# Will this change to a Trainium2 kernel pass its check?

The kernel runs 3 model parts in a row (pe, gru, lumina) on the 8 cores of one Trainium2 chip. It is written with Tile and Bass and kept as a source tree under src/, which a build step joins into one file. The check builds it, runs it in the instruction-level simulator with the race detector on, and compares the outputs with a reference. The source before the change passes.

## The change

~~~diff
--- a/src/gru/layer.py
+++ b/src/gru/layer.py
@@ -27,5 +27,5 @@
     steps.run(k, g, entry.spread, entry.last, between)
     tables.use(k, tables.ATTENTION)
     late = output.rows(k, g, 4, 2, 0, [(k.dve, g.mul_n[5])], sb.g_y1[:, 1])
-    return g, late, lambda: output.rows(k, g, 0, 4, 2, [(k.act, g.sig_z[5])], sb.g_y1[:, 0])
+    return g, late, lambda: output.rows(k, g, 0, 4, 3, [], sb.g_y1[:, 0])
 
--- a/src/gru/plan.py
+++ b/src/gru/plan.py
@@ -5,20 +5,20 @@
 ROWS = (
     ("g_w_in", W0, (P, 6, 2304), BF, "down", "gru"),
     ("g_w_back", W0 + 27648, (P, 6, 2304), BF, "down", "gru"),
-    ("g_w_o", W0 + 55296, (P, 6, 768), BF, "down", "gru_out"),
+    ("g_w_o", W0 + 55296, (P, 6, 768), BF, "down", "l_wo"),
     ("g_h", G0, (P, 2, 192), F32, "down", "gru"),
     ("g_hb", G0 + 1536, (P, 192), BF, "down", "gru"),
     ("g_hT", G0 + 1920, (P, 6, 7, 32), BF, "down", "gru_out"),
     ("g_xT", G0 + 4608, (P, 6, 6, 32), BF, "down", "gru_out"),
     ("g_b_in", G0 + 6912, (1, 2304), BF, "down", "gru"),
-    ("g_b_o", G0 + 11520, (1, 768), BF, "down", "gru_out"),
+    ("g_b_o", G0 + 11520, (1, 768), BF, "down", "l_wo"),
     ("g_r", A0 + 25856, (P, 192), F32, "gru", "gru"),
     ("g_z", A0 + 26624, (P, 192), F32, "gru", "gru"),
     ("g_xn", A0 + 34688, (P, 2, 192), F32, "gru", "gru"),
     ("g_u", A0 + 28160, (P, 192), F32, "gru", "gru"),
     ("g_t", A0 + 28928, (P, 192), F32, "gru", "gru"),
     ("g_n", A0 + 29696, (P, 192), F32, "gru", "gru"),
-    ("g_hC", A0 + 33536, (P, 6, 6, 16), BF, "gru", "gru_out"),
-    ("g_y1", A0 + 30464, (P, 2, 768), BF, "gru", "l_in"),
+    ("g_hC", A0 + 33536, (P, 6, 6, 16), BF, "gru", "l_wo"),
+    ("g_y1", A0 + 30464, (P, 2, 768), BF, "gru", "l_wo"),
 )
 
--- a/src/lumina/layer.py
+++ b/src/lumina/layer.py
@@ -1,7 +1,7 @@
 from src.common import tables
 from src.common.warm import warm
 from src.lumina import attention, enter, load, mlp, mod, output, project
-BANK_SPARE = 7
+BANK_SPARE = 2
 def prefetch_early(k):
     for key, out, in_ in load.projection_weights(k):
         k.stream.push(key, out, in_, [(k.pe, k.up_done[7])])
@@ -14,8 +14,7 @@
         self.batch, self.mark = enter.load_angles(k), None
     def make(self, k):
         self.mark = enter.tables(k, self.batch)
-def heads(k, angles):
-    ones = enter.blank(k)
+def heads(k, angles, ones):
     warm(k, BANK_SPARE, 8)
     h = enter.spread(k, mod.gains(k))
     turns, v = project.run(k, h, angles, ones)
--- a/src/lumina/mlp.py
+++ b/src/lumina/mlp.py
@@ -23,8 +23,9 @@
         k.dve.after(k.act, silu[j])
         hid[j] = k.dve.mark(nc.vector.tensor_mul(sb.l_hid[:, j], sb.l_sg[:, j % 2], up))
     return hid
-def run(k, x2_mark, sent):
+def run(k, x2_mark):
     nc, sb = k.nc, k.sb
+    k.send_free = k.x.sent
     hid = hidden(k)
     k.stream.wait(k.pe, "l_down")
     spreads = []
@@ -35,7 +36,7 @@
         for j in range(HC):
             k.pe.after(k.dve, hid[j])
             inst = nc.tensor.matmul(ps, lhsT=sb.l_w_down[:, j, m * P : (m + 1) * P], rhs=sb.l_hid[:, j], start=(j == 0), stop=(j == HC - 1))
-        spreads.append(reduce.spread(k, m, ps, k.pe.mark(inst), sent))
+        spreads.append(reduce.spread(k, m, ps, k.pe.mark(inst)))
     reduce.exchange(k, "ff", spreads, "h2")
     ff, mark = reduce.total(k, "ff", BANK_SUM, [])
     gate = mod.vector(k, GATE_M, 0, KC).unsqueeze(2).broadcast_to([P, KC, OWN])
--- a/src/lumina/output.py
+++ b/src/lumina/output.py
@@ -18,7 +18,7 @@
             k.pe.after(*spreads[m - 4])
         nc.tensor.matmul(ps, lhsT=sb.l_w_o[:, 0, cols], rhs=sb.l_mix[:, 0], start=True, stop=False)
         mark = k.pe.mark(nc.tensor.matmul(ps, lhsT=sb.l_w_o[0:64, 1, cols], rhs=sb.l_mix[0:64, 1], start=False, stop=True))
-        spreads.append(reduce.spread(k, m, ps, mark, 0))
+        spreads.append(reduce.spread(k, m, ps, mark))
     reduce.exchange(k, "att", spreads, "nall")
 def finish(k, x_mark):
     nc, sb = k.nc, k.sb
--- a/src/lumina/plan.py
+++ b/src/lumina/plan.py
@@ -58,12 +58,10 @@
     ("l_y", V0 + 29696, (P, 12, 32), BF, "l_down", "end"),
     ("l_yn", V0 + 30464, (32, 1536), BF, "l_down", "end"),
 )
-HEADS_USE = (
-    "k_mats", "k_eps", "k_minus", "v_cols", "l_mod", "l_g1", "l_g2", "l_nall", "l_hT", "l_cosT", "l_sinT",
-    "l_sq", "l_rs", "l_ln", "l_qg", "l_t1", "l_t2", "l_qa", "l_ka", "l_va", "l_PT", "l_lnr", "l_rl", "l_m2", "l_mix", "l_send", "l_recv", "l_w_qkv",
-    "l_w_o", "l_w_gate", "l_w_up", "l_w_down",
+MIDDLE_USE = (
+    "k_mats", "k_eps", "pe_y0", "g_w_o", "g_hC", "g_b_o", "g_y1", "l_mod", "l_g2", "l_recv", "l_x2", "l_xT", "l_x2b", "l_c", "l_sq2", "l_rstd",
+    "l_h2", "l_h2all",
 )
-MIDDLE_USE = ("k_mats", "k_eps", "l_mod", "l_g2", "l_recv", "l_x2", "l_xT", "l_x2b", "l_c", "l_sq2", "l_rstd", "l_h2", "l_h2all")
 TAIL_USE = (
     "k_mats", "l_mod", "l_recv", "l_x2", "l_h2all", "l_w_gate", "l_w_up", "l_w_down", "l_sg", "l_hid", "l_send", "l_c2", "l_y", "l_yn",
 )
--- a/src/lumina/reduce.py
+++ b/src/lumina/reduce.py
@@ -1,9 +1,9 @@
 from src.lumina.config import KC, OWN
-def spread(k, m, ps, mark, free):
+def spread(k, m, ps, mark):
     dst, src = k.sb.l_send[:, :, m], ps.rearrange("p (s t) -> p s t", t=OWN)
     line, copy = ((k.act, k.nc.scalar.copy), (k.dve, k.nc.vector.tensor_copy))[m % 2]
     line.after(k.pe, mark)
-    k.x.departed(line, free)
+    k.x.departed(line, k.send_free)
     return line, line.mark(copy(dst, src))
 def exchange(k, key, spreads, behind):
     for line, mark in spreads[-2:]:
--- a/src/main.py
+++ b/src/main.py
@@ -16,7 +16,7 @@
         self.pe, self.act, self.dve = Line(tc, nc.tensor, "pe"), Line(tc, nc.scalar, "act"), Line(tc, nc.vector, "dve")
         self.pool, self.sp = Line(tc, nc.gpsimd, "pool"), Line(tc, nc.sync, "sp")
         self.stream, self.x = Stream(tc, self.sp), Exchange(tc, nc)
-        self.up_done = {}
+        self.up_done, self.send_free = {}, 0
         self.sb = Arena(tc.nc, [*consts.ROWS, *vectors.ROWS, *pe_plan.ROWS, *gru_plan.ROWS, *lumina_plan.ROWS])
         consts.name_matrices(self.sb)
 def input_shard_spec():
--- a/src/pe/plan.py
+++ b/src/pe/plan.py
@@ -40,7 +40,7 @@
     ("pe_h2", A0 + 15360, (P, 8, 160), BF, "wo", "up"),
     ("pe_rstd", A0 + 17920, (P, 2, 160), F32, "wo", "wo"),
     ("pe_hid", A0 + 29184, (P, 32, 160), BF, "up", "down"),
-    ("pe_y0", A0 + 19200, (P, 8, 160), BF, "down", "gru_out"),
+    ("pe_y0", A0 + 19200, (P, 8, 160), BF, "down", "l_wo"),
     ("pe_y0n", A0 + 21760, (P, 2, 1024), BF, "down", "gru_out"),
 )
 
--- a/src/schedule.py
+++ b/src/schedule.py
@@ -18,26 +18,28 @@
         angles = lumina.Angles(k)
         g, late, early = gru.run(k, entry)
         x = enter.norm_and_send(k, g, late)
+        ones = enter.blank(k)
         wide, narrow = mlp.rows(k, y)
+        k.pe.after(k.dve, narrow)
+        angles.make(k)
         k.x.arrived(k.pool, "nall")
         y0.send(k, 0, 128, sb.pe_y0n[:, 0], (k.act, wide))
         y0.send(k, 128, 32, sb.pe_y0n[0:32, 1], (k.dve, narrow))
+        lumina.prefetch_late(k)
+        lumina.heads(k, angles.mark, ones)
+        y0.arrived(k, k.sp)
+    with passage(k, "middle", plan.MIDDLE_USE, (y1,)):
         y1.send(k, 64, 32, sb.g_y1[0:32, 1], (k.act, late))
-        y1.send(k, 0, 64, sb.g_y1[0:64, 0], (k.act, early()))
-        angles.make(k)
-    with passage(k, "heads", plan.HEADS_USE, (y0, y1)):
-        lumina.prefetch_late(k)
-        lumina.heads(k, angles.mark)
+        first = early()
+        y1.send(k, 0, 64, sb.g_y1[0:64, 0], (k.act, first))
+        k.pe.after(k.act, first)
+        x2 = lumina.middle(k, x)
         y1.arrived(k, k.sp)
-        y0.arrived(k, k.sp)
-    y1.store(k, k.outs[1], 6, 0)
-    with passage(k, "middle", plan.MIDDLE_USE):
-        x2 = lumina.middle(k, x)
-        sent = k.x.sent
         k.x.arrived(k.sp, "h2")
     y0.store(k, k.outs[0], 10, 0)
+    y1.store(k, k.outs[1], 6, 0)
     with passage(k, "tail", plan.TAIL_USE, (y2,)):
-        rows = mlp_of_lumina.run(k, x2, sent)
+        rows = mlp_of_lumina.run(k, x2)
         y2.send(k, 0, 32, sb.l_yn[:, :], *rows)
         k.x.departed(k.pool, k.x.sent)
         y2.arrived(k, k.sp)
~~~

## Review

No result has been printed yet; the change moves the early GRU output rows and the y1 sends into the middle passage, and the angle tables ahead of the y0 sends. This look asks how src/schedule.py orders the passages, sends and arrivals before the change.

~~~text
$ cat -n src/schedule.py | sed -n '1,60p'
1	from concourse import mybir
2	from src.common.results import Rows
3	from src.common.sections import passage, trunk
4	from src.gru import layer as gru
5	from src.lumina import enter, plan
6	from src.lumina import layer as lumina
7	from src.lumina import mlp as mlp_of_lumina
8	from src.pe import layer as pe
9	from src.pe import mlp
10	def run(k):
11	    with k.tc.manual_schedule(engines={mybir.EngineType.SP}):
12	        stages(k)
13	def stages(k):
14	    sb = k.sb
15	    y0, y1, y2 = Rows(k, "y0", 160, 1024), Rows(k, "y1", 96, 768), Rows(k, "y2", 32, 1536)
16	    with trunk(k, "trunk"):
17	        y, entry = pe.run(k)
18	        angles = lumina.Angles(k)
19	        g, late, early = gru.run(k, entry)
20	        x = enter.norm_and_send(k, g, late)
21	        wide, narrow = mlp.rows(k, y)
22	        k.x.arrived(k.pool, "nall")
23	        y0.send(k, 0, 128, sb.pe_y0n[:, 0], (k.act, wide))
24	        y0.send(k, 128, 32, sb.pe_y0n[0:32, 1], (k.dve, narrow))
25	        y1.send(k, 64, 32, sb.g_y1[0:32, 1], (k.act, late))
26	        y1.send(k, 0, 64, sb.g_y1[0:64, 0], (k.act, early()))
27	        angles.make(k)
28	    with passage(k, "heads", plan.HEADS_USE, (y0, y1)):
29	        lumina.prefetch_late(k)
30	        lumina.heads(k, angles.mark)
31	        y1.arrived(k, k.sp)
32	        y0.arrived(k, k.sp)
33	    y1.store(k, k.outs[1], 6, 0)
34	    with passage(k, "middle", plan.MIDDLE_USE):
35	        x2 = lumina.middle(k, x)
36	        sent = k.x.sent
37	        k.x.arrived(k.sp, "h2")
38	    y0.store(k, k.outs[0], 10, 0)
39	    with passage(k, "tail", plan.TAIL_USE, (y2,)):
40	        rows = mlp_of_lumina.run(k, x2, sent)
41	        y2.send(k, 0, 32, sb.l_yn[:, :], *rows)
42	        k.x.departed(k.pool, k.x.sent)
43	        y2.arrived(k, k.sp)
44	    y2.store(k, k.outs[2], 2, 0)
~~~

The result showed three passages after trunk, with early() and both y1 sends inside trunk before the change, and that passage and trunk come from src/common/sections.py. This look asks what a passage does with its list of tiles, its Rows tuple and the semaphores.

~~~text
$ cat -n src/common/sections.py | sed -n '1,80p'
1	from contextlib import contextmanager
2	def trunk(k, name):
3	    return k.tc.tile_critical(name=name)
4	@contextmanager
5	def passage(k, name, uses, rows=()):
6	    fin = k.tc.alloc_semaphore(f"fin_{name}")
7	    lines = (k.pe, k.act, k.dve, k.pool, k.sp)
8	    done = {(fin, len(lines)): k.sb.whole(uses)}
9	    done |= {(r.got, 1): [r.buf[:, :, :]] for r in rows}
10	    with k.tc.tile_critical(name=name, done=done):
11	        yield
12	        for line in lines:
13	            line.after(line, line.n)
14	            line.e.nop().then_inc(fin, 1)
~~~

The result showed that a passage ends with one fin increment per line and that each Rows in the tuple adds a done entry of its got semaphore with count 1. This look asks where the lumina tiles lie and over which stages, beside the GRU tiles now held until l_wo, and which tiles HEADS_USE and MIDDLE_USE name.

~~~text
$ cat -n src/lumina/plan.py | sed -n '1,69p'
1	from src.common.names import BF, F32, P
2	from src.pe.plan import A0
3	W0 = 68608
4	V0 = 4096
5	L0, L1 = A0, A0 + 29184 + 18048
6	ROWS = (
7	    ("l_w_qkv", W0, (P, 12, 576), BF, "down", "l_qkv"),
8	    ("l_w_o", W0 + 13824, (P, 2, 1536), BF, "down", "l_wo"),
9	    ("l_w_mod0", A0 + 29184, (P, 12, 640), BF, "wo", "wo"),
10	    ("l_w_mod3", A0 + 44544, (P, 12, 128), BF, "wo", "wo"),
11	    ("l_w_mod1", 4096, (P, 12, 256), BF, "att", "wo"),
12	    ("l_w_mod2", A0 + 20736, (P, 12, 128), BF, "wo", "wo"),
13	    ("l_w_gate", W0 + 47616, (P, 12, 512), BF, "gru", "l_ff"),
14	    ("l_w_up", W0 + 59904, (P, 12, 512), BF, "gru", "l_ff"),
15	    ("l_w_down", W0 + 72192, (P, 4, 1536), BF, "gru", "l_down"),
16	    ("l_silu", 3264, (P, 12), BF, "start", "wo"),
17	    ("l_modown", 3296, (P, 9), F32, "start", "gru"),
18	    ("l_mod", 3360, (P, 8, 9), F32, "start", "end"),
19	    ("l_g1", 3648, (P, 12), F32, "start", "end"),
20	    ("l_g2", 3712, (P, 12), F32, "start", "end"),
21	    ("l_th", 3776, (P, 12), F32, "start", "gru"),
22	    ("l_c0", 3872, (P, 12), F32, "start", "gru"),
23	    ("l_n", L0, (P, 768), BF, "l_in", "l_in"),
24	    ("l_nT", L0 + 1536, (P, 6, 32), BF, "l_in", "l_in"),
25	    ("l_nall", L0 + 7680, (P, 8, 6, 32), BF, "up", "l_in"),
26	    ("l_xT", L1, (P, 6, 32), BF, "l_in", "l_wo"),
27	    ("l_angx", W0 + 84480, (P, 8, 2, 32, 2), BF, "gru", "l_in"),
28	    ("l_angn", W0 + 86528, (P, 2, 2, 32), BF, "gru", "l_in"),
29	    ("l_cosT", W0 + 86784, (P, 256), BF, "gru", "l_qkv"),
30	    ("l_sinT", W0 + 87296, (P, 256), BF, "gru", "l_qkv"),
31	    ("l_recv", V0, (P, 8, 384), BF, "l_in", "l_down"),
32	    ("l_h2all", V0 + 6144, (P, 8, 12, 32), BF, "l_in", "l_ff"),
33	    ("l_hT", V0 + 12288, (P, 12, 256), BF, "l_in", "l_qkv"),
34	    ("l_sq", V0 + 18432, (P, 3, 256), BF, "l_qkv", "l_qkv"),
35	    ("l_rs", V0 + 19968, (P, 3, 256), F32, "l_qkv", "l_qkv"),
36	    ("l_ln", V0 + 23040, (P, 3, 256), F32, "l_qkv", "l_qkv"),
37	    ("l_qg", V0 + 26112, (P, 3, 256), BF, "l_qkv", "l_qkv"),
38	    ("l_t1", V0 + 27648, (P, 3, 256), BF, "l_qkv", "l_qkv"),
39	    ("l_t2", V0 + 29184, (P, 3, 256), BF, "l_qkv", "l_qkv"),
40	    ("l_qa", V0 + 30720, (P, 3, 256), BF, "l_in", "l_att"),
41	    ("l_ka", V0 + 32256, (P, 3, 256), BF, "l_in", "l_att"),
42	    ("l_va", V0 + 33792, (P, 2, 3, 128), BF, "l_in", "l_att"),
43	    ("l_PT", V0 + 35328, (P, 3, 2, 256), BF, "l_att", "l_att"),
44	    ("l_lnr", V0 + 38400, (P, 2, 256), F32, "l_att", "l_att"),
45	    ("l_rl", V0 + 40448, (P, 2, 256), F32, "l_att", "l_att"),
46	    ("l_m2", V0 + 42496, (P, 6), BF, "l_att", "l_att"),
47	    ("l_mix", V0 + 42528, (P, 2, 256), BF, "l_att", "l_wo"),
48	    ("l_send", V0 + 43552, (P, 8, 12, 32), BF, "l_wo", "l_down"),
49	    ("l_x2", V0 + 18432, (P, 12, 32), F32, "l_wo", "l_down"),
50	    ("l_x2b", V0 + 19968, (P, 12, 32), BF, "l_wo", "l_wo"),
51	    ("l_c", V0 + 20736, (P, 12, 32), F32, "l_wo", "l_wo"),
52	    ("l_sq2", V0 + 22272, (P, 12, 32), BF, "l_wo", "l_wo"),
53	    ("l_rstd", V0 + 23040, (P, 2, 32), F32, "l_wo", "l_wo"),
54	    ("l_h2", V0 + 23296, (P, 12, 32), BF, "l_wo", "l_wo"),
55	    ("l_hid", V0 + 24064, (P, 4, 256), BF, "l_ff", "l_down"),
56	    ("l_sg", V0 + 26112, (P, 2, 256), F32, "l_ff", "l_ff"),
57	    ("l_c2", V0 + 28160, (P, 12, 32), F32, "l_down", "l_down"),
58	    ("l_y", V0 + 29696, (P, 12, 32), BF, "l_down", "end"),
59	    ("l_yn", V0 + 30464, (32, 1536), BF, "l_down", "end"),
60	)
61	HEADS_USE = (
62	    "k_mats", "k_eps", "k_minus", "v_cols", "l_mod", "l_g1", "l_g2", "l_nall", "l_hT", "l_cosT", "l_sinT",
63	    "l_sq", "l_rs", "l_ln", "l_qg", "l_t1", "l_t2", "l_qa", "l_ka", "l_va", "l_PT", "l_lnr", "l_rl", "l_m2", "l_mix", "l_send", "l_recv", "l_w_qkv",
64	    "l_w_o", "l_w_gate", "l_w_up", "l_w_down",
65	)
66	MIDDLE_USE = ("k_mats", "k_eps", "l_mod", "l_g2", "l_recv", "l_x2", "l_xT", "l_x2b", "l_c", "l_sq2", "l_rstd", "l_h2", "l_h2all")
67	TAIL_USE = (
68	    "k_mats", "l_mod", "l_recv", "l_x2", "l_h2all", "l_w_gate", "l_w_up", "l_w_down", "l_sg", "l_hid", "l_send", "l_c2", "l_y", "l_yn",
69	)
~~~

This look asks at which offsets src/gru/plan.py sets W0 and G0 and which rows stand there before the change.

~~~text
$ cat -n src/gru/plan.py | sed -n '1,23p'
1	from src.common.names import BF, F32, P
2	from src.pe.plan import A0
3	W0 = 4096
4	G0 = A0 + 29184 + 10240
5	ROWS = (
6	    ("g_w_in", W0, (P, 6, 2304), BF, "down", "gru"),
7	    ("g_w_back", W0 + 27648, (P, 6, 2304), BF, "down", "gru"),
8	    ("g_w_o", W0 + 55296, (P, 6, 768), BF, "down", "gru_out"),
9	    ("g_h", G0, (P, 2, 192), F32, "down", "gru"),
10	    ("g_hb", G0 + 1536, (P, 192), BF, "down", "gru"),
11	    ("g_hT", G0 + 1920, (P, 6, 7, 32), BF, "down", "gru_out"),
12	    ("g_xT", G0 + 4608, (P, 6, 6, 32), BF, "down", "gru_out"),
13	    ("g_b_in", G0 + 6912, (1, 2304), BF, "down", "gru"),
14	    ("g_b_o", G0 + 11520, (1, 768), BF, "down", "gru_out"),
15	    ("g_r", A0 + 25856, (P, 192), F32, "gru", "gru"),
16	    ("g_z", A0 + 26624, (P, 192), F32, "gru", "gru"),
17	    ("g_xn", A0 + 34688, (P, 2, 192), F32, "gru", "gru"),
18	    ("g_u", A0 + 28160, (P, 192), F32, "gru", "gru"),
19	    ("g_t", A0 + 28928, (P, 192), F32, "gru", "gru"),
20	    ("g_n", A0 + 29696, (P, 192), F32, "gru", "gru"),
21	    ("g_hC", A0 + 33536, (P, 6, 6, 16), BF, "gru", "gru_out"),
22	    ("g_y1", A0 + 30464, (P, 2, 768), BF, "gru", "l_in"),
23	)
~~~

The plan lines answer the placement question for g_w_o: it ends at 4096+55296+9216=68608, where l_w_qkv starts. Candidate hazards: PSUM bank 3 and bank 2 reuse, lost act wait, send_free count. This look asks what output.rows does.

~~~text
$ cat -n src/gru/output.py | sed -n '1,21p'
1	from src.common.names import P
2	from src.gru.config import FIRST_BLOCK, KC, SEQ, UNITS
3	def rows(k, g, first, steps, bank, free, out):
4	    nc, sb = k.nc, k.sb
5	    n, x0 = steps * SEQ, SEQ * (FIRST_BLOCK + first)
6	    ps = sb.bank(bank, 2)[0:n]
7	    for line, mark in free:
8	        k.pe.after(line, mark)
9	    k.pe.after(k.dve, g.compact[first + steps - 1])
10	    for i in range(8):
11	        k.stream.wait(k.pe, f"g_w_o{i}")
12	    for at, width in ((0, 512), (512, 256)):
13	        cols = slice(at, at + width)
14	        for c in range(KC):
15	            lhs = sb.g_hC[:, c, first : first + steps].rearrange("p s b -> p (s b)")
16	            nc.tensor.matmul(ps[:, cols], lhsT=lhs, rhs=sb.g_w_o[:, c, cols], start=(c == 0), stop=False)
17	        for c in range(at // P, (at + width) // P):
18	            nc.tensor.matmul(ps[:, c * P : (c + 1) * P], lhsT=sb.pe_y0[:, c, x0 : x0 + n], rhs=sb.k_ident[:, :], start=False, stop=False)
19	        inst = nc.tensor.matmul(ps[:, cols], lhsT=sb.k_ones[0:1, 0:n], rhs=sb.g_b_o[:, cols], start=False, stop=True)
20	    k.act.after(k.pe, k.pe.mark(inst))
21	    return k.act.mark(nc.scalar.copy(out[0:n], ps[:, 0:UNITS]))
~~~

Lines 6 to 21 showed that early() now writes banks 3 and 4 and that act copies them. This look asks what src/lumina/enter.py does in blank, tables, spread and norm_and_send, and with which banks and waits.

~~~text
$ cat -n src/lumina/enter.py | sed -n '1,62p'
1	from src.common import consts, norm, rope
2	from src.common.lines import Batch
3	from src.common.names import ALU, P
4	from src.lumina import load, mod
5	from src.lumina.config import EPS, KC, SHIFT_A, XC
6	BANK_X, BANK_N, BANK_ANGLES = 5, 6, 7
7	def turn(k, rows, mark, bank, out, copier):
8	    ps = k.sb.bank_bf(bank)[:, 0 : XC * 32]
9	    k.pe.after(*mark)
10	    for c in range(XC):
11	        inst = k.nc.tensor.transpose(ps[:, c * 32 : (c + 1) * 32], rows[:, c * P : (c + 1) * P], k.sb.k_ident[0:32, 0:32])
12	    copier.after(k.pe, k.pe.mark(inst))
13	    copy = k.nc.scalar.copy if copier is k.act else k.nc.vector.tensor_copy
14	    return copier.mark(copy(out.rearrange("p c t -> p (c t)"), ps))
15	def norm_and_send(k, g, rows_mark):
16	    nc, sb = k.nc, k.sb
17	    y = sb.g_y1[0:32, 1]
18	    k.dve.after(k.act, rows_mark)
19	    for i in range(2):
20	        inst = nc.vector.bn_stats(sb.v_st[0:32, 0, i], y[:, 384 * i : 384 * i + 384])
21	    k.dve.chain(inst)
22	    stats = k.dve.mark(nc.vector.bn_aggr(sb.v_mv[0:32, 0], sb.v_st[0:32, 0].rearrange("p a b -> p (a b)")))
23	    rs = sb.v_rs[0:32, 0:1]
24	    k.pool.after(k.dve, stats)
25	    k.pool.chain(nc.gpsimd.tensor_scalar_add(rs, sb.v_mv[0:32, 0, 1:2], EPS))
26	    root = k.pool.mark(consts.inverse_root(k, rs, 1, 32))
27	    k.dve.after(k.pool, root)
28	    k.dve.after(k.dve, stats)
29	    n = k.dve.mark(nc.vector.tensor_scalar(out=sb.l_n[0:32, :], in0=y, scalar1=sb.v_mv[0:32, 0, 0:1], scalar2=rs, op0=ALU.subtract, op1=ALU.mult))
30	    k.pe.after(k.act, g.heads[6])
31	    k.pe.after(k.dve, g.tails[6])
32	    x = turn(k, y, (k.act, rows_mark), BANK_X, sb.l_xT[:, :, :], k.act)
33	    k.pool.after(k.dve, turn(k, sb.l_n[0:32, :], (k.dve, n), BANK_N, sb.l_nT[:, :, :], k.dve))
34	    k.x.gather("nall", sb.l_nall[:, :, :, :].rearrange("p r c t -> p r (c t)"), sb.l_nT[:, :, :].rearrange("p c t -> p (c t)"), (k.pool, "mod"))
35	    return x
36	def load_angles(k):
37	    batch = Batch(k.tc, "l_angles")
38	    k.pool.after(k.pe, k.down_done)
39	    load.angles(k, batch)
40	    return batch
41	def tables(k, batch):
42	    sb = k.sb
43	    batch.done(k.pool)
44	    angles = rope.Tables(sb.l_angx, BANK_ANGLES)
45	    angles.add(k, [(sb.l_angn[:, i], out[:, :].rearrange("p (c s b) -> p s c b", s=2, b=16)) for i, out in enumerate((sb.l_cosT, sb.l_sinT))])
46	    return angles.copied
47	def blank(k):
48	    nc, sb = k.nc, k.sb
49	    nc.vector.memset(sb.l_qa[64:128, :, :], 0.0)
50	    nc.vector.memset(sb.l_ka[64:128, :, :], 1.0)
51	    return k.dve.mark(nc.vector.memset(sb.l_va[:, :, :, :], 1.0))
52	def spread(k, gains):
53	    sb, marks = k.sb, []
54	    k.act.after(k.dve, gains)
55	    k.dve.after(k.dve, gains)
56	    for line in (k.dve, k.act):
57	        k.x.arrived(line, "nall")
58	    for c in range(KC):
59	        dst = sb.l_hT[:, c].rearrange("p (r t) -> p r t", t=32)
60	        line = (k.dve, k.act)[c % 2]
61	        marks.append((line, norm.affine(k, line, dst, sb.l_nall[:, :, c % XC], sb.l_g1[:, c : c + 1], mod.vector(k, SHIFT_A, c))))
62	    return marks
~~~

Blank writes l_qa, l_ka and l_va from 34816 after the dve turn, which waits on pe. The trunk takes no done, so y0.buf loses its got entry. This look asks where the docs explain tile_critical, its end barrier, and what a body's done entries do for later readers and writers.

~~~text
$ grep -rnE 'done=|tile_critical' docs
(library or docs, not printed)
~~~

The grep pointed to docs/trainium-docs/programming-models/02-tile.md lines 118 to 160. This look asks which tensors must be in done, what happens to a tensor left out, and how a body without done ends.

~~~text
$ cat -n docs/trainium-docs/programming-models/02-tile.md | sed -n '116,168p'
(library or docs, not printed)
~~~

Lines 118 to 160 showed that a body without done drains at exit and that middle waits for it at entry, so y0.store and early() follow the trunk. Heads loses that drain. This look asks which banks src/lumina/project.py writes first, and with which waits.

~~~text
$ cat -n src/lumina/project.py | sed -n '1,62p'
1	from src.common import norm, rope, vectors
2	from src.common.names import ACT, ALU, P
3	from src.lumina.config import KC, TILES, TOKENS
4	BANKS_MEAN, BANKS_V = (3, 4, 5), (6, 7)
5	LOADS = (("l_qkv0",), ("l_qkv1",), ("l_qkv2", "l_qkv3"))
6	def packs(sb):
7	    low, high = slice(0, 64), slice(64, 128)
8	    return (
9	        ("lumina_gq", [(low, sb.l_qa[0:64, 0]), (high, sb.l_qa[0:64, 1])]),
10	        ("lumina_gk", [(low, sb.l_ka[0:64, 0]), (high, sb.l_ka[0:64, 1])]),
11	        ("lumina_gqk", [(low, sb.l_qa[0:64, 2]), (high, sb.l_ka[0:64, 2])]),
12	    )
13	def product(k, i, h):
14	    nc, sb = k.nc, k.sb
15	    ps = sb.bank(i)[:, 0:TOKENS]
16	    for key in LOADS[i]:
17	        k.stream.wait(k.pe, key)
18	    for c in range(KC):
19	        k.pe.after(*h[c])
20	        inst = nc.tensor.matmul(ps, lhsT=sb.l_w_qkv[:, c, i * P : (i + 1) * P], rhs=sb.l_hT[:, c], start=(c == 0), stop=(c == KC - 1))
21	    raw = k.pe.mark(inst)
22	    k.act.after(k.pe, raw)
23	    return raw, k.act.mark(nc.scalar.activation(out=sb.l_sq[:, i], in_=ps, func=ACT.Square))
24	def head_norm(k, i, raw, square, gain):
25	    nc, sb = k.nc, k.sb
26	    ms = sb.bank(BANKS_MEAN[i])[:, 0:TOKENS]
27	    k.pe.after(k.act, square)
28	    mean = k.pe.mark(nc.tensor.matmul(ms, lhsT=sb.k_head[:, :], rhs=sb.l_sq[:, i], start=True, stop=True))
29	    m = norm.root(k, BANKS_MEAN[i], TOKENS, mean, 1, sb.k_eps[:, 1:2], sb.l_ln[:, i], sb.l_rs[:, i])
30	    k.dve.after(k.pe, raw)
31	    k.dve.after(k.act, m)
32	    return k.dve.mark(nc.vector.scalar_tensor_tensor(out=sb.l_qg[:, i], in0=sb.bank(i)[:, 0:TOKENS], scalar=vectors.col(k, gain), in1=sb.l_rs[:, i], op0=ALU.mult, op1=ALU.mult))
33	def values(k, t, h):
34	    nc, sb = k.nc, k.sb
35	    ps = sb.bank(BANKS_V[t])[:, 0:192]
36	    k.stream.wait(k.pe, "l_qkv4")
37	    for c in range(KC):
38	        inst = nc.tensor.matmul(ps, lhsT=sb.l_hT[:, c, t * P : (t + 1) * P], rhs=sb.l_w_qkv[:, c, 384:576], start=(c == 0), stop=(c == KC - 1))
39	    k.act.after(k.pe, k.pe.mark(inst))
40	    for head in range(3):
41	        at = 64 * (head % 2)
42	        inst = nc.scalar.copy(sb.l_va[:, t, head, at : at + 64], ps[:, 64 * head : 64 * head + 64])
43	    return k.act.mark(inst)
44	def run(k, h, tables, ones):
45	    sb = k.sb
46	    raws, squares, turns = {}, {}, {}
47	    plan = packs(sb)
48	    k.pe.after(k.act, tables)
49	    raws[0], squares[0] = product(k, 0, h)
50	    raws[1], squares[1] = product(k, 1, h)
51	    normed = {0: head_norm(k, 0, raws[0], squares[0], plan[0][0])}
52	    raws[2], squares[2] = product(k, 2, h)
53	    normed[1] = head_norm(k, 1, raws[1], squares[1], plan[1][0])
54	    k.act.after(k.dve, ones)
55	    values(k, 0, h)
56	    normed[2] = head_norm(k, 2, raws[2], squares[2], plan[2][0])
57	    for i in range(3):
58	        if i == 1:
59	            v = values(k, 1, h)
60	        k.dve.after(k.act, tables)
61	        turns[i] = rope.rotate(k, sb.l_qg[:, i], (k.dve, normed[i]), TOKENS, sb.l_cosT[:, :], sb.l_sinT[:, :], i, (k.dve, normed[i]), sb.l_t1[:, i], sb.l_t2[:, i], plan[i][1])
62	    return turns, v
~~~

Lines 48 to 59 showed that pe waits for the act angle mark before bank 0 and for spread marks before banks 1 to 7. This look asks which banks rows() in src/pe/mlp.py uses, which engines read them, and what wide and narrow cover.

~~~text
$ cat -n src/pe/mlp.py | sed -n '1,61p'
1	from src.common import vectors
2	from src.common.names import ACT, ALU, P
3	from src.pe.config import HIDDEN, KC, OWN
4	from src.pe.plan import DN_HEAD
5	HC = HIDDEN // P
6	BANKS = (0, 1, 2, 3, 6, 7, 4, 5)
7	BANKS_ROWS = (4, 7)
8	def up(k, ready, busy):
9	    nc, sb = k.nc, k.sb
10	    act = {}
11	    for line, mark in ready:
12	        k.pe.after(line, mark)
13	    for j in range(HC):
14	        ps = sb.bank(BANKS[j % 8])[:, 0:OWN]
15	        if j % 4 == 0:
16	            k.stream.wait(k.pe, f"w_up{j // 4}")
17	        k.pe.after(k.act, act.get(j - 8))
18	        k.pe.after(k.dve, busy[1] if BANKS[j % 8] == busy[0] else None)
19	        for c in range(KC):
20	            inst = nc.tensor.matmul(ps, lhsT=sb.w_up[:, j // 4, c, (j % 4) * P : (j % 4 + 1) * P], rhs=sb.pe_h2[:, c], start=(c == 0), stop=(c == KC - 1))
21	        k.act.after(k.pe, k.pe.mark(inst))
22	        act[j] = k.act.mark(nc.scalar.activation(out=sb.pe_hid[:, j], in_=ps, func=ACT.Gelu_apprx_tanh, bias=vectors.col(k, "pe_b_up", j), scale=1.0))
23	        if j % 4 == 3:
24	            k.up_done[j // 4] = k.pe.n
25	    bias = sb.v_bdls[:, :].unsqueeze(2).broadcast_to([P, KC, OWN])
26	    k.dve.after(*ready[0])
27	    return act, k.dve.mark(nc.vector.tensor_tensor(out=sb.pe_x2[:, :, :], in0=sb.pe_x2[:, :, :], in1=bias, op=ALU.add))
28	def down(k, act, x2_mark, follow):
29	    nc, sb = k.nc, k.sb
30	    y = {}
31	    for m in range(KC):
32	        ps = sb.bank(BANKS[m % 4])[:, 0:OWN]
33	        k.pe.after(k.act, act[24 + m % 4])
34	        k.pe.after(k.dve, y.get(m - 4))
35	        for j in range(HC):
36	            if m == 0:
37	                k.pe.after(k.act, act[j])
38	                if j % 4 == 0:
39	                    k.stream.wait(k.pe, f"w_dn{j // 4}")
40	            w = sb.w_dn[:, j] if j < DN_HEAD else sb.w_dn_tail[:, j - DN_HEAD]
41	            inst = nc.tensor.matmul(ps, lhsT=w[:, m * P : (m + 1) * P], rhs=sb.pe_hid[:, j], start=(j == 0), stop=(j == HC - 1))
42	        k.dve.after(k.pe, k.pe.mark(inst))
43	        k.dve.after(k.dve, x2_mark)
44	        y[m] = k.dve.mark(
45	            nc.vector.scalar_tensor_tensor(out=sb.pe_y0[:, m], in0=ps, scalar=vectors.col(k, "pe_ls_m", m), in1=sb.pe_x2[:, m], op0=ALU.mult, op1=ALU.add)
46	        )
47	        follow(m, y[m])
48	    k.down_done = k.pe.n
49	    return y
50	def rows(k, y):
51	    nc, sb = k.nc, k.sb
52	    a, b = sb.bank_bf(BANKS_ROWS[0]), sb.bank_bf(BANKS_ROWS[1])[0:32]
53	    for m in range(KC):
54	        k.pe.after(k.dve, y[m])
55	        nc.tensor.transpose(a[:, m * P : (m + 1) * P], sb.pe_y0[:, m, 0:P], sb.k_ident[:, :])
56	        inst = nc.tensor.transpose(b[:, m * P : (m + 1) * P], sb.pe_y0[:, m, P:OWN], sb.k_ident[:, :])
57	    turned = k.pe.mark(inst)
58	    k.act.after(k.pe, turned)
59	    k.dve.after(k.pe, turned)
60	    wide = k.act.mark(nc.scalar.copy(sb.pe_y0n[:, 0], a))
61	    return wide, k.dve.mark(nc.vector.tensor_copy(sb.pe_y0n[0:32, 1], b))
~~~

rows() answered: banks 4 and 7 are read by act and dve, covered by the tables mark and narrow. This look asks which banks each part of src claims, which lines call warm, and which lines wait for departed sends or reference the bank constants.

~~~text
$ grep -rnE 'BANK|bank\(|bank_bf\(|warm\(|departed\(|HEADS_USE|rope\.Tables' src
src/pe/first.py:16:    angles = rope.Tables(sb.pe_angx, project.BANK_SPARE)
src/pe/first.py:27:            norm.turn(k, n, t - 2, (0, 1), project.BANK_SPARE, IDLE.get(t, 0))
src/pe/norm.py:32:    ps = sb.bank_bf(bank).rearrange("p (k t) -> p k t", k=KC)
src/pe/norm.py:33:    warm(k, spare, idle)
src/pe/output.py:4:BANKS = (0, 1, 2, 3)
src/pe/output.py:5:BANKS_NORM = (4, 5)
src/pe/output.py:10:        ps = sb.bank_bf(banks[half])[:, 0 : 4 * OWN].rearrange("p (k t) -> p k t", k=4)
src/pe/output.py:34:        ps = sb.bank(BANKS[m % 4])[:, 0:OWN]
src/pe/output.py:48:        sb.k_eps[:, 0:1], BANKS_NORM, sb.pe_h2[:, :, :], lambda i: vectors.col(k, "pe_g_m", i), lambda i: vectors.col(k, "pe_b_m", i), idle,
src/pe/layer.py:39:    k.cols = vectors.turn(k, loads.late, project.BANK_SPARE)
src/pe/layer.py:42:    warm(k, 5, 12)
src/pe/layer.py:53:            warm(k, 6, 4)
src/pe/layer.py:56:            warm(k, 6, 4)
src/pe/layer.py:59:    act, x2_mark = mlp.up(k, h2, (mod.BANK, mod.send(k, k.mod, h2)))
src/pe/layer.py:62:        k.x.departed(line, k.x.sent)
src/pe/mlp.py:6:BANKS = (0, 1, 2, 3, 6, 7, 4, 5)
src/pe/mlp.py:7:BANKS_ROWS = (4, 7)
src/pe/mlp.py:14:        ps = sb.bank(BANKS[j % 8])[:, 0:OWN]
src/pe/mlp.py:18:        k.pe.after(k.dve, busy[1] if BANKS[j % 8] == busy[0] else None)
src/pe/mlp.py:32:        ps = sb.bank(BANKS[m % 4])[:, 0:OWN]
src/pe/mlp.py:52:    a, b = sb.bank_bf(BANKS_ROWS[0]), sb.bank_bf(BANKS_ROWS[1])[0:32]
src/pe/project.py:4:BANK_Q, BANK_K, BANKS_TURN, BANK_V, BANK_SPARE = 2, 3, (4, 5), 6, 7
src/pe/project.py:9:    ps, pv = sb.bank(BANK_Q), sb.bank(BANK_K)[:, 0:P]
src/pe/project.py:38:    for which, bank in enumerate((BANK_Q, BANK_K)):
src/pe/project.py:39:        ps = sb.bank(bank)[:, 0:n]
src/pe/project.py:44:    ps = sb.bank(BANK_V)[:, 0:n]
src/pe/project.py:53:    for which, bank in enumerate((BANK_Q, BANK_K)):
src/pe/project.py:58:            k.nc.scalar.activation(out=k.sb.pe_qb[:, which, 0:n], in_=k.sb.bank(bank)[:, 0:n], func=ACT.Identity, bias=k.sb.v_cqk[:, which : which + 1], scale=1.0)
src/pe/project.py:69:            k, sb.pe_qb[:, which, 0:n], (k.act, s.raw[i, which]), n, sb.pe_cosT[:, cols], sb.pe_sinT[:, cols], BANKS_TURN[which],
src/pe/project.py:75:    ps = sb.bank(BANK_V)[:, 0:n].rearrange("p (t f) -> p t f", f=P)
src/pe/attention.py:5:BANKS_MAX, BANKS_SCORE, BANKS_OUT = (0, 2), (4, 5), (6, 7)
src/pe/attention.py:11:        self.max_ring, self.score_ring = softmax.Pass(BANKS_MAX), softmax.Pass(BANKS_SCORE)
src/pe/attention.py:41:    s.weighed[j, h, t] = softmax.value_unit(k, sb.bank(BANKS_OUT[h])[:, 0:n], sb.pe_va[:, t, h * P : h * P + P], probs[:, t, 0:n], s.scored[job, t], t == 0, t == TILES - 1)
src/pe/attention.py:48:    k.act.chain(softmax.log(k, sb.pe_ln[mine, 0:n], sb.bank(BANKS_OUT[h])[sums, 0:n]))
src/pe/attention.py:54:    src = sb.bank(BANKS_OUT[h])[mine, 0:n].rearrange("p (c w) -> p c w", w=each)
src/gru/output.py:6:    ps = sb.bank(bank, 2)[0:n]
src/gru/state.py:3:BANK_A, BANK_B = 5, 6
src/gru/state.py:16:    a, b = sb.bank_bf(BANK_A)[:, 0:P], sb.bank_bf(BANK_B)[:, 0:P]
src/gru/steps.py:5:BANKS_A, BANKS_B, BANK_SPARE = (0, 1), (2, 3), 7
src/gru/steps.py:28:    products(k, sb.g_xT[:, :, s], sb.g_w_in, "r", sb.bank(BANKS_A[s % 2]), True, sb.g_b_in[:, :])
(106 lines in all)
~~~

Open: the last readers of bank 2 before warm in heads now writes it without a drain. This look asks which engines read banks 2 and 3 in src/gru/steps.py.

~~~text
$ cat -n src/gru/steps.py | sed -n '34,98p'
34	    sb = k.sb
35	    k.act.after(k.pe, mark)
36	    k.act.after(k.dve, g.new.get(s - 2))
37	    g.copied[s] = k.act.mark(k.nc.scalar.copy(sb.g_xn[:, s % 2], sb.bank(BANKS_B[s % 2])[:, EACH : 2 * EACH]))
38	def state_part(k, g, s):
39	    sb, h = k.sb, k.sb.g_hT[:, :, s]
40	    k.pe.after(k.act, g.heads[s])
41	    k.pe.after(k.dve, g.tails[s])
42	    first = products(k, h, sb.g_w_back, "r n", sb.bank(BANKS_A[s % 2]), False)
43	    k.pe.after(k.act, g.copied[s])
44	    return first, products(k, h, sb.g_w_back, "z", sb.bank(BANKS_B[s % 2]), False)
45	def gates(k, g, s, marks):
46	    nc, sb = k.nc, k.sb
47	    a, b = sb.bank(BANKS_A[s % 2]), sb.bank(BANKS_B[s % 2])
48	    old = sb.g_h[:, s % 2]
49	    k.act.after(k.pe, marks[0])
50	    sig_r = k.act.mark(nc.scalar.activation(out=sb.g_r[:, :], in_=a[:, 0:EACH], func=ACT.Sigmoid))
51	    k.act.after(k.pe, marks[1])
52	    k.act.after(k.dve, g.new.get(s - 1))
53	    g.sig_z[s] = k.act.mark(nc.scalar.activation(out=sb.g_z[:, :], in_=b[:, 0:EACH], func=ACT.Sigmoid))
54	    k.dve.after(k.act, sig_r)
55	    g.mul_n[s] = k.dve.chain(nc.vector.tensor_mul(sb.g_t[:, :], sb.g_r[:, :], a[:, EACH : 2 * EACH]))
56	    k.act.after(k.dve, k.dve.mark(nc.vector.tensor_add(sb.g_t[:, :], sb.g_t[:, :], sb.g_xn[:, s % 2])))
57	    tanh = k.act.mark(nc.scalar.activation(out=sb.g_n[:, :], in_=sb.g_t[:, :], func=ACT.Tanh))
58	    k.dve.after(k.act, tanh)
59	    k.dve.chain(nc.vector.tensor_sub(sb.g_u[:, :], old, sb.g_n[:, :]))
60	    k.dve.after(k.act, g.sig_z[s])
61	    k.dve.chain(nc.vector.tensor_mul(sb.g_u[:, :], sb.g_u[:, :], sb.g_z[:, :]))
62	    k.dve.after(k.pe, g.turned[s])
63	    return k.dve.mark(nc.vector.tensor_add(sb.g_hb[:, :], sb.g_n[:, :], sb.g_u[:, :]))
64	def keep_state(k, g, s):
65	    sb = k.sb
66	    g.new[s] = k.dve.mark(k.nc.vector.tensor_add(sb.g_h[:, (s + 1) % 2], sb.g_n[:, :], sb.g_u[:, :]))
67	    k.act.after(k.dve, g.new[s])
68	    k.dve.after(k.dve, g.new[s])
69	def first_state(k, g, small):
70	    small.done(k.dve)
71	    small.done(k.pe)
72	    first = k.dve.mark(k.nc.vector.tensor_copy(k.sb.g_h[:, 0], k.sb.g_hb[:, :]))
73	    g.turned[0], g.heads[0], g.tails[0] = state.turn(k, 0, [])
74	    k.dve.after(k.dve, first)
75	def run(k, g, spread, y_last, between):
76	    for i in range(2):
77	        k.stream.wait(k.pe, f"g_w_in{i}")
78	    k.pe.after(k.dve, spread)
79	    k.pe.after(k.dve, y_last)
80	    input_r(k, g, 0)
81	    keep_xn(k, g, 0, input_zn(k, g, 0))
82	    for i in range(8):
83	        k.stream.wait(k.pe, f"g_w_back{i}")
84	    for s in range(STEPS):
85	        ready = gates(k, g, s, state_part(k, g, s))
86	        if s + 1 < STEPS:
87	            mark = input_zn(k, g, s + 1)
88	        else:
89	            warm(k, BANK_SPARE, 9)
90	        if s < len(between):
91	            between[s]()
92	        g.turned[s + 1], g.heads[s + 1], g.tails[s + 1] = state.turn(k, s + 1, [(k.dve, ready)])
93	        keep_state(k, g, s)
94	        if s + 1 < STEPS:
95	            input_r(k, g, s + 1)
96	            keep_xn(k, g, s + 1, mark)
97	        g.compact[s] = state.compact(k, g, s)
98	    return g
~~~

Lines 37, 50, 53 and 55 showed act and dve reading the GRU banks; both are covered by the waits in enter.turn before warm writes bank 2. This call is to find out whether the simulator and the comparison accept the changed kernel.

## Verdict

1. The change puts heads in the trunk, so heads loses its entry wait, and moves early() and both y1 sends into middle, with early() on banks 3 and 4.
2. Memory: g_w_o ends at 4096+55296+9216=68608, where l_w_qkv starts. l_send ends at 4096+43552+6144=53792, below g_w_o at 59392.
3. blank overwrites g_w_back bytes; enter.turn line 12 makes dve wait for pe after the GRU matmuls, before blank.
4. Bank 2: its last GRU read, the one that yields sig_z[4], is on act before the late copy, for which turn makes pe wait, so warm follows. Bank 7: pe waits for narrow before the angle tables, and for the act tables mark at the start of project.run, before its products. That mark also covers act on banks 0, 1, 4 and 5; spread marks cover dve on bank 6.
5. Banks 3 and 4: the draining trunk precedes middle; k.pe.after(k.act, first) precedes lumina.middle.
6. Counts: send_free is 0 in heads, then x.sent after middle, as sent was. y0.store follows the sp arrivals.
7. The heaviest risk, the lost heads entry wait, is covered.

Forecast: passes.

## The check

~~~text
tile_stack_pe_gru_lumina.py: 44 modules, 1730 lines
Relative error of output 0 in the simulator: 2.944e-03
Relative error of output 1 in the simulator: 3.911e-03
Relative error of output 2 in the simulator: 4.379e-03
1 passed
~~~

## What the pass rests on

The check passed, with output errors of 2.944e-03, 3.911e-03 and 4.379e-03. This run is to find out whether the added wait of pe for narrow is what keeps the angle transposes off bank 7 while dve still reads it.

The line k.pe.after(k.dve, narrow) in src/schedule.py guards PSUM bank 7. In mlp.rows dve copies pe_y0n from that bank, and enter.tables then lets pe transpose the angles into the same bank. Before the change, the y0 send made pool wait for narrow ahead of the pool copies that the angle transposes await. Now angles.make comes before that send. Without the line no printed wait orders the dve read before the pe write, so a data race should be reported.

~~~diff
--- a/src/schedule.py
+++ b/src/schedule.py
@@ -20,7 +20,6 @@
         x = enter.norm_and_send(k, g, late)
         ones = enter.blank(k)
         wide, narrow = mlp.rows(k, y)
-        k.pe.after(k.dve, narrow)
         angles.make(k)
         k.x.arrived(k.pool, "nall")
         y0.send(k, 0, 128, sb.pe_y0n[:, 0], (k.act, wide))
~~~

Data race: the race detector likely raises RaceCondition on psum_banks between the dve copy of bank 7 in src/pe/mlp.py line 61 and the pe transposes in src/common/rope.py line 19.

~~~text
tile_stack_pe_gru_lumina.py: 44 modules, 1729 lines
E   concourse.bass_interp.WorkerRaceCondition: Worker process crashed during simulation: 4 (exit code 1)
E   Worker 4 raised bass_rust.PsumBankConflict: PSUM bank conflict (core 3): PE WRITE(psum_banks) and the earlier DVE READ(psum_banks) both use PSUM bank 7, partitions 0-31, and nothing orders them: the earlier instruction is DVE instruction #237 and engine PE is only synchronized with DVE instructions through #233. Two engines may not access one 2048-byte PSUM bank within the same 32-partition quadrant at the same time, reads included and whether or not their bytes overlap (here partitions 0-31 on DVE and 0-127 on PE): the bank is one single-ported RAM per partition and the hardware does not arbitrate. On trn2 the NEFF runs to completion and NRT reports TRAINIUM_NC_ERROR_TYPE_PSUM_COLLISION (NRT_EXEC_COMPLETED_WITH_ERR, code 1004), a colliding read can return corrupted data and a colliding Activation or DVE write is mostly dropped; measured for every pairing of a PE write, an Activation read or write and a DVE read or write in one block, clean across quadrants and across banks. Order the two with a semaphore wait, or put them on different banks. (neuron-cc's scheduler fences such pa
E   Prior Instruction I-3471 : DVE TensorCopy wait:S[line_pe]>=293 out=[dt.bfloat16@timed_kernel/pe_y0n_154_set+1024:[[2048, 32], [1, 1024]]] in=[dt.bfloat16@psum_banks_set+7168:[[8192, 32], [1, 1024]]]  update:S[line_dve]++1 layer=timed_kernel
E   Current Instruction I-3478 :  PE Matmult wait:S[line_pool]>=46 out=[dt.bfloat16@psum_banks_set+7168:[[8192, 128], [1, 128]]] in=[dt.bfloat16@timed_kernel/k_mats_101_set:[[512, 128], [1, 128]], dt.bfloat16@timed_kernel/l_angx_192_set:[[1024, 128], [1, 128]]] start_tensor_calc=True stop_tensor_calc=True is_transpose=True tile_size=(128, 128) tile_position=(0, 0)  layer=timed_kernel
E   Prior READ AP: PhysicalAccessPattern(ap=[[8192, 32], [1, 1024]], offset=7168, dtype=dt.bfloat16, dynamic_ap_info=None, memref='psum_banks', memsetref='psum_banks_set', shape_register=None, bass_ap=None)
E   Current WRITE AP: PhysicalAccessPattern(ap=[[8192, 128], [1, 128]], offset=7168, dtype=dt.bfloat16, dynamic_ap_info=None, memref='psum_banks', memsetref='psum_banks_set', shape_register=None, bass_ap=None)
E   Prior Instruction Traceback:
E     File "test_sim_stack_pe_gru_lumina.py", line 1161, in test_tile_stack_pe_gru_lumina
E       _rtest()
E     File "test_sim_stack_pe_gru_lumina.py", line 867, in test_tile_stack_pe_gru_lumina
E       _ret = tile_stack_pe_gru_lumina_kernel(tc, ins, outs)
E     File "src/main.py:35, in tile_stack_pe_gru_lumina_kernel
E       schedule__run(k)
E     File "src/schedule.py:12, in schedule__run
E       schedule__stages(k)
E     File "src/schedule.py:22, in schedule__stages
E       wide, narrow = pe_mlp__rows(k, y)
E     File "src/pe/mlp.py:61, in pe_mlp__rows
E       return wide, k.dve.mark(nc.vector.tensor_copy(sb.pe_y0n[0:32, 1], b))
E   Current Instruction Traceback:
E     File "test_sim_stack_pe_gru_lumina.py", line 1161, in test_tile_stack_pe_gru_lumina
E       _rtest()
E     File "test_sim_stack_pe_gru_lumina.py", line 867, in test_tile_stack_pe_gru_lumina
E       _ret = tile_stack_pe_gru_lumina_kernel(tc, ins, outs)
E     File "src/main.py:35, in tile_stack_pe_gru_lumina_kernel
E       schedule__run(k)
E     File "src/schedule.py:12, in schedule__run
E       schedule__stages(k)
E     File "src/schedule.py:23, in schedule__stages
E       angles.make(k)
E     File "src/lumina/layer.py:16, in make
E       self.mark = lumina_enter__tables(k, self.batch)
E     File "src/lumina/enter.py:45, in lumina_enter__tables
E       angles.add(k, [(sb.l_angn[:, i], out[:, :].rearrange("p (c s b) -> p s c b", s=2, b=16)) for i, out in enumerate((sb.l_cosT, sb.l_sinT))])
E     File "src/common/rope.py:19, in add
E       inst = nc.tensor.transpose(ps[:, (4 * i + t) * common_names__P : (4 * i + t + 1) * common_names__P], src, sb.k_ident[:, :])
1 failed
~~~

## Why

In the changed src/schedule.py, `k.pe.after(k.dve, narrow)` makes pe wait on dve's line semaphore until dve has copied from PSUM bank 7 into pe_y0n (src/pe/mlp.py line 61); the angle transposes of src/common/rope.py line 19 then write into that bank. With that line removed, the check failed on bank 7 between these two accesses: pe was synchronized with dve only through #233, and the read was #237. The runs do not isolate the lost heads entry wait, banks 3 and 4, or send_free. The forecast of the second run named RaceCondition; worker 4 raised PsumBankConflict. To carry away: bank 7 held with the y0 send that takes narrow written ahead of the angle tables, as before the change, and with pe's own wait for narrow ahead of them, and failed with neither.

Read before the verdict: src/schedule.py:1-60, src/common/sections.py:1-80, src/lumina/plan.py:1-69, src/gru/plan.py:1-23, src/gru/output.py:1-21, src/lumina/enter.py:1-62, docs/trainium-docs/programming-models/02-tile.md:116-168, src/lumina/project.py:1-62, src/pe/mlp.py:1-61, src/gru/steps.py:34-98.
